# Will this change to a Trainium2 kernel pass its check?

The kernel runs 3 model parts in a row (retnet, t5enc, opt) on the 8 cores of one Trainium2 chip. It is written with Tile and Bass and kept as a source tree under src/, which a build step joins into one file. The check builds it, runs it in the instruction-level simulator with the race detector on, and compares the outputs with a reference. The source before the change passes.

## The change

~~~diff
--- a/src/common/costs.py
+++ b/src/common/costs.py
@@ -3,7 +3,8 @@
 WARM_SPARE = 300
 PE_FLOOR = 60
 EVACUATE = 1400
-SEND = 2600
-PER_COLUMN = 11.5
+SOURCE = 900
+SEND = 1500
+PER_COLUMN = 11.0
 PACE = 4000
 
--- a/src/common/exchange.py
+++ b/src/common/exchange.py
@@ -1,5 +1,5 @@
 from math import prod
-from src.common.costs import PER_COLUMN, SEND
+from src.common.costs import PER_COLUMN, SEND, SOURCE
 from src.common.dims import CORES, J, KT, P
 from src.common.env import BF, F32
 GROUPS = [list(range(CORES))]
@@ -23,21 +23,22 @@
         names += [*self.rows] + [f"o{i}{c}" for i in range(len(env.outs)) for c in range(CHUNKS)]
         self.cc = ctx.enter_context(env.tc.collective(replica_groups=GROUPS, sems=len(names), shared_outs=every))
         self.slots = dict(zip(names, self.cc.sems))
-    def send(self, dst, src, slot, **pattern):
+    def send(self, dst, src, slot, after=SOURCE, **pattern):
         inc = self.cc.remote_dma_broadcast_einops(dst, src, remote_sem=self.slots[slot], **pattern)
         columns = prod(src.shape[1:]) / (CORES if "rearrange" in pattern else 1)
-        self.env.fabric = max(self.env.fabric, self.env.now + SEND / 2) + PER_COLUMN * columns
+        self.env.fabric = max(self.env.fabric, self.env.now + after) + PER_COLUMN * columns
         self.cc.wait_inc(self.slots[slot], inc, acquire=[dst])
+        return self.env.fabric + SEND
     def feature_view(self, place):
         return place.cut(self.features[place.buffer][:], KT, place.pad)
     def part_view(self, place, j):
         tile = self.parts[place.buffer][:, j, :, :]
         return place.cut(tile.rearrange("p r t -> p (r t)"), CORES)
-    def gather(self, place, j, src):
+    def gather(self, place, j, src, after):
         dst = self.feature_view(place).rearrange("p (r j) t -> p r j t", j=J)[:, :, j, 0 : place.n]
-        self.send(dst, src, f"h{place.slot}{j}", repeat=GATHER)
+        return self.send(dst, src, f"h{place.slot}{j}", after, repeat=GATHER)
     def swap(self, place, j, src):
-        self.send(self.part_view(place, j), src, f"r{place.slot}{j}", rearrange=SWAP)
+        return self.send(self.part_view(place, j), src, f"r{place.slot}{j}", rearrange=SWAP)
     def gather_rows(self, place, src, kind="s"):
         m, n = src.shape[1:]
         slot = f"{kind}{place.slot}"
--- a/src/common/linear.py
+++ b/src/common/linear.py
@@ -1,3 +1,7 @@
+from src.common.dims import J, KT
+ARRIVAL = sorted(range(KT), key=lambda k: k % J)
+def by_arrival(pairs):
+    return [pairs[k] for k in ARRIVAL] if len(pairs) == KT else pairs
 def accumulate(env, out, pairs):
     last = len(pairs) - 1
     for i, (lhsT, rhs) in enumerate(pairs):
@@ -6,7 +10,7 @@
     for m in tiles:
         yield from env.stream.wait(weight.pieces(m))
         bank = env.bank(area)
-        accumulate(env, bank[:, 0:width], list(zip(weight.columns(m), moving, strict=True)))
+        accumulate(env, bank[:, 0:width], by_arrival(list(zip(weight.columns(m), moving, strict=True))))
         evacuate(m, bank[:, 0:width])
         yield 0
 def tiles_by_token(env, area, tokens, weight, width, blocks, evacuate):
@@ -14,7 +18,7 @@
     for i, block in enumerate(blocks):
         bank = env.bank(area)
         out = bank[0 : block.size, 0:width]
-        accumulate(env, out, list(zip(tokens(block), weight.rows(), strict=True)))
+        accumulate(env, out, by_arrival(list(zip(tokens(block), weight.rows(), strict=True))))
         evacuate(i, block, out)
         yield 0
 
--- a/src/common/project.py
+++ b/src/common/project.py
@@ -1,4 +1,4 @@
-from src.common.costs import EVACUATE, PER_COLUMN, SEND
+from src.common.costs import EVACUATE
 from src.common.dims import CORES, J, P
 from src.common.env import ALU, BF
 from src.common.evac import copy
@@ -9,22 +9,21 @@
     yield from env.stream.wait(weight.names)
     if env.in_partial:
         yield lambda: not env.in_partial
-    env.in_partial, parts = True, []
+    env.in_partial, parts, arrivals = True, [], []
     for j in range(J):
         out = env.tile(f"part_{j}", [P, CORES, n], BF)
         yield from tiles_by_feature(
             env, "wide", weight, moving, range(j, J * CORES, J), n,
             lambda m, bank: copy(env, out[:, m // J, :], bank),
         )
-        env.exchange.swap(place, j, out[:])
+        arrivals.append(env.exchange.swap(place, j, out[:]))
         parts.append(out)
     env.stream.done(*weight.names)
     if sums:
         yield EVACUATE
         sums(parts)
     env.in_partial = False
-def arrival(chunk):
-    return EVACUATE + SEND + PER_COLUMN * chunk.size
+    return arrivals
 def collect(env, place, j):
     parts = env.exchange.part_view(place, j)
     bank = env.bank("wide")
--- a/src/common/residual.py
+++ b/src/common/residual.py
@@ -2,32 +2,36 @@
 from src.common.costs import EVACUATE
 from src.common.dims import J, P
 from src.common.env import ALU, BF
-from src.common.weave import Soon
+from src.common.weave import Soon, until
+GAINED = 1400
 def send_gained(env, place, x, gain, j, chunk):
     out = env.tile(f"send_{place.slot}", [P, chunk.size], BF)
     env.nc.vector.tensor_scalar(out[:], x, env.vectors.column(gain, j), None, ALU.mult)
-    env.exchange.gather(place, j, out[:])
-def send(env, place, x, gain, eps, chunk):
-    for j in range(J - 1):
-        send_gained(env, place, x[:, j, :], gain, j, chunk)
-    scale = yield from send_squares(env, place, x, eps, chunk)
-    send_gained(env, place, x[:, J - 1, :], gain, J - 1, chunk)
-    yield project.arrival(chunk)
-    return scale
+    return env.exchange.gather(place, j, out[:], GAINED)
 def send_squares(env, place, x, eps, chunk, kind="s"):
     tiles = stats.squares(env, x, chunk)
     yield Soon(EVACUATE)
     row = stats.sum_rows(env, tiles, chunk)
     return stats.Scale(env, env.exchange.gather_rows(place, row[:], kind), eps, chunk)
-def add_and_send(env, place, before, after, gain, eps, chunk):
-    yield Soon(project.arrival(chunk))
+def finish(env, place, x, gain, eps, chunk):
+    scale = yield from send_squares(env, place, x, eps, chunk)
+    arrival = send_gained(env, place, x[:, J - 1, :], gain, J - 1, chunk)
+    yield until(env, arrival)
+    return scale
+def send(env, place, x, gain, eps, chunk):
+    for j in range(J - 1):
+        send_gained(env, place, x[:, j, :], gain, j, chunk)
+    return (yield from finish(env, place, x, gain, eps, chunk))
+def add_and_send(env, place, arrivals, before, after, gain, eps, chunk):
     for j in range(J):
+        yield Soon(until(env, arrivals[j]))
         project.add(env, after[:, j, :], before[:, j, :], project.collect(env, place, j))
         if j < J - 1:
             send_gained(env, place, after[:, j, :], gain, j, chunk)
-            yield Soon(0)
-    scale = yield from send_squares(env, place, after[:], eps, chunk)
-    send_gained(env, place, after[:, J - 1, :], gain, J - 1, chunk)
-    yield project.arrival(chunk)
-    return scale
+    return (yield from finish(env, place, after[:], gain, eps, chunk))
+def add(env, place, arrivals, before, out, bias=None):
+    for j in range(J):
+        yield Soon(until(env, arrivals[j]))
+        total, column = project.collect(env, place, j), bias and env.vectors.column(bias, j)
+        project.add(env, out[:, j, :], before[:, j, :], total, column)
 
--- a/src/common/stats.py
+++ b/src/common/stats.py
@@ -19,7 +19,7 @@
     return bank[:, 0 : chunk.size]
 def squares(env, x, chunk):
     square = env.tile(f"square_{chunk.index}", [P, J, chunk.size], BF)
-    env.nc.scalar.activation(square[:], x, ACT.Square)
+    env.nc.vector.tensor_tensor(square[:], x, x, ALU.mult)
     return [square[:, j, :] for j in range(J)]
 class Scale:
     def __init__(self, env, every, eps, chunk):
--- a/src/opt/layer.py
+++ b/src/opt/layer.py
@@ -2,7 +2,7 @@
 from src.common.dims import J, P
 from src.common.env import BF, F32
 from src.common.exchange import Place
-from src.common.weave import Soon
+from src.common.weave import until
 from src.opt import attention, config, mlp, norm, qkv
 from src.opt.mask import Mask
 class Layers:
@@ -22,8 +22,7 @@
             if j < J - 1:
                 stream.send(j, f"opt{i}.g_{which}", centred)
         scale = yield from residual.send_squares(env, stream.place, centred[:], config.EPS, c, "v")
-        stream.send(J - 1, f"opt{i}.g_{which}", centred)
-        yield project.arrival(c)
+        yield until(env, stream.send(J - 1, f"opt{i}.g_{which}", centred))
         return h, scale
     def attend(self, i, h, scale, stream, c):
         env, folded = self.env, self.folded[i, "a"]
@@ -36,13 +35,8 @@
         mix = yield from attention.run(env, folded, self.mask, q, self.keys[i], self.values[i], c)
         self.attended += 1
         moving = [mix[:, j, :] for j in range(mix.shape[1])]
-        yield from project.partial(env, f"opt{i}.o", moving, 2, stream.place, c, stream.part_sums(f"opt{i}.b_o"))
-    def add(self, stream, after, bias, c):
-        yield Soon(project.arrival(c))
-        stream.update_mean()
-        for j in range(J):
-            total = project.collect(self.env, stream.place, j)
-            project.add(self.env, after[:, j, :], stream.x[:, j, :], total, self.env.vectors.column(bias, j))
+        sums = stream.part_sums(f"opt{i}.b_o")
+        return (yield from project.partial(env, f"opt{i}.o", moving, 2, stream.place, c, sums))
     def line(self, c, before):
         env = self.env
         self.mask = self.mask or Mask(env)
@@ -51,18 +45,17 @@
         for i in range(config.LAYERS):
             yield lambda: len(self.keys[i]) == c.index
             h, scale = yield from self.norm(i, "a", qkv.TILES, stream, c)
-            yield from self.attend(i, h, scale, stream, c)
-            yield from self.add(stream, stream.x, f"opt{i}.b_o", c)
+            arrivals = yield from self.attend(i, h, scale, stream, c)
+            yield from residual.add(env, stream.place, arrivals, stream.x, stream.x, f"opt{i}.b_o")
+            yield from stream.update_mean()
             h, scale = yield from self.norm(i, "m", config.HIDDEN_TILES, stream, c)
             sums = stream.part_sums(f"opt{i}.b_down")
             last = i + 1 == config.LAYERS
-            yield from mlp.run(env, i, h, self.folded[i, "m"], scale, None if last else sums, stream.place, c)
+            sums = None if last else sums
+            arrivals = yield from mlp.run(env, i, h, self.folded[i, "m"], scale, sums, stream.place, c)
+            after = env.tile(f"opt_out_{c.index}", [P, J, c.size], BF) if last else stream.x
+            yield from residual.add(env, stream.place, arrivals, stream.x, after, f"opt{i}.b_down")
             if not last:
-                yield from self.add(stream, stream.x, f"opt{i}.b_down", c)
-        yield Soon(project.arrival(c))
-        out = env.tile(f"opt_out_{c.index}", [P, J, c.size], BF)
-        for j in range(J):
-            total, bias = project.collect(env, stream.place, j), env.vectors.column(f"opt{i}.b_down", j)
-            project.add(env, out[:, j, :], stream.x[:, j, :], total, bias)
-        yield from output.deliver(env, out, c, 2, project.arrival(c))
+                yield from stream.update_mean()
+        yield from output.deliver(env, after, c, 2, 5_000)
 
--- a/src/opt/mlp.py
+++ b/src/opt/mlp.py
@@ -22,5 +22,5 @@
     env.stream.done(*weight.names)
     yield EVACUATE
     moving = [hidden[:, m, :] for m in range(config.HIDDEN_TILES)]
-    yield from partial(env, f"opt{layer}.down", moving, 2, place, chunk, sums)
+    return (yield from partial(env, f"opt{layer}.down", moving, 2, place, chunk, sums))
 
--- a/src/opt/norm.py
+++ b/src/opt/norm.py
@@ -4,7 +4,7 @@
 from src.common.linear import accumulate
 from src.common.residual import send_gained
 from src.common.stats import sum_rows, total
-from src.common.weave import Soon
+from src.common.weave import Soon, until
 ROWS = SEND + EVACUATE
 class Stream:
     def __init__(self, env, before, place, chunk):
@@ -21,6 +21,7 @@
     def send_sums(self, tiles):
         row = sum_rows(self.env, tiles, self.chunk)
         self.sums = self.env.exchange.gather_rows(self.place, row[:])
+        self.arrival = self.env.fabric + SEND
     def part_sums(self, bias):
         def send(parts):
             env, shape = self.env, [P, self.chunk.size]
@@ -28,13 +29,14 @@
             self.send_sums(tiles + [env.vectors.exact(bias, j).broadcast_to(shape) for j in range(J)])
         return send
     def update_mean(self):
+        yield Soon(until(self.env, self.arrival))
         v = self.env.nc.vector
         sums = total(self.env, self.sums, self.chunk)
         v.scalar_tensor_tensor(self.mean[:], sums, 1.0 / D, self.mean[:], ALU.mult, ALU.add)
     def centre(self, j, centred):
         self.env.nc.vector.tensor_tensor(centred[:, j, :], self.x[:, j, :], self.mean[:], ALU.subtract)
     def send(self, j, gain, centred):
-        send_gained(self.env, self.place, centred[:, j, :], gain, j, self.chunk)
+        return send_gained(self.env, self.place, centred[:, j, :], gain, j, self.chunk)
 class Folded:
     def __init__(self, env, norm_bias, tiles):
         self.env, self.columns = env, env.tile("opt_folded", [P, tiles], F32)
--- a/src/retnet/inputs.py
+++ b/src/retnet/inputs.py
@@ -14,7 +14,7 @@
         env.nc.sync.dma_start(out=rows[:], in_=x[b.start : b.stop, :])
         out.append(rows)
     return out
-def turn(env, every, chunk, blocks):
+def turn(env, every, chunk, blocks, between):
     nc = env.nc
     squares = env.tile(f"ret_cols_{chunk.index}", [P, len(blocks)], F32)
     for i, (b, rows) in enumerate(zip(chunk.blocks, blocks)):
@@ -24,16 +24,20 @@
             turned = transpose_blocks(env, "wide", [rows[:, q * P : (q + 1) * P] for q in range(k, k + HALF)])
             gain = env.vectors.columns("ret.g_a", k, HALF).unsqueeze(2).broadcast_to([P, HALF, P])
             nc.vector.tensor_tensor(every[:, k : k + HALF, b.here], turned, gain, ALU.mult)
-            yield 0
+            yield between
     scale = env.tile(f"ret_cols_{chunk.index}", [P, len(blocks)], F32)
     inverse_root(env, scale[:], squares[:], 1.0 / D, config.EPS)
     yield EVACUATE
     return scale
-def own_features(env, chunk, core):
+def load_own(env, chunk, core):
+    rows = env.tile(f"ret_own_{chunk.index}", [P, len(chunk.blocks), FS], BF)
+    x = env.ins["retnet_x"][chunk.start : chunk.stop, bass.ds(core * FS, FS)]
+    env.nc.gpsimd.dma_start(out=rows[:], in_=x.rearrange("(b p) f -> p b f", p=P))
+    return rows
+def own_features(env, chunk, own):
     out = env.tile(f"res_{chunk.index}", [P, J, chunk.size], F32)
-    for b in chunk.blocks:
-        rows = env.tile("ret_own", [P, FS], BF)
-        env.nc.gpsimd.dma_start(out=rows[:], in_=env.ins["retnet_x"][b.start : b.stop, bass.ds(core * FS, FS)])
+    for i, b in enumerate(chunk.blocks):
+        rows = own[:, i, :]
         turned = transpose_blocks(env, "small", [rows[:, j * P : (j + 1) * P] for j in range(J)])
         copy(env, out[:, :, b.here], turned)
     return out
--- a/src/retnet/layer.py
+++ b/src/retnet/layer.py
@@ -2,52 +2,63 @@
 from src.common.dims import J, P
 from src.common.env import BF
 from src.common.exchange import Place
-from src.common.weave import Soon
 from src.retnet import config, inputs, mlp, qkvg, retention, tables
+BETWEEN = 4000
 class Layer:
     def __init__(self, env):
         self.env = env
-        self.rows = {config.CHUNKS[0]: inputs.load_blocks(env, config.CHUNKS[0])}
+        first, second = config.CHUNKS
+        self.rows = {first: inputs.load_blocks(env, first)}
         env.vectors.load(env.nc.scalar)
-        self.angle_rows = tables.load_angles(env)
+        angle_rows = tables.load_angles(env)
         env.stream.start()
+        self.rows[second] = inputs.load_blocks(env, second)
         env.vectors.turn()
-        self.angles, self.fade, self.core = None, None, None
+        self.angle_rows, self.angles, self.fade, self.res, self.turned = angle_rows, None, None, {}, {}
         self.keys, self.values, self.mixed = [], [], set()
-    def prepare(self):
-        self.core = self.env.nc.gpsimd.partition_id()
-        self.fade = tables.fade(self.env)
-        self.env.consts.more(self.env)
-    def more_vectors(self):
-        for _ in self.env.vectors.groups[1:]:
-            self.env.vectors.load(self.env.nc.gpsimd)
-        yield 20_000
-        for _ in self.env.vectors.groups[1:]:
-            self.env.vectors.turn()
-            yield 0
+    def place(self, c):
+        return Place(c, c.index, c.index)
+    def inputs(self):
+        env = self.env
+        first, second = config.CHUNKS
+        views = {c: env.exchange.feature_view(self.place(c)) for c in config.CHUNKS}
+        scale = yield from inputs.turn(env, views[first], first, self.rows[first], 0)
+        self.angles = tables.angles(env, self.angle_rows)
+        self.turned[first] = views[first], scale
+        core = env.nc.gpsimd.partition_id()
+        own = {c: inputs.load_own(env, c, core) for c in config.CHUNKS}
+        for _ in env.vectors.groups[1:]:
+            env.vectors.load(env.nc.gpsimd)
+        yield 3 * BETWEEN
+        scale = yield from inputs.turn(env, views[second], second, self.rows[second], BETWEEN)
+        self.turned[second] = views[second], scale
+        fade = tables.start_fade(env)
+        yield BETWEEN
+        self.fade = tables.finish_fade(env, fade)
+        for c in config.CHUNKS:
+            self.res[c] = inputs.own_features(env, c, own[c])
+            yield BETWEEN
+        env.consts.more(env)
+        for _ in env.vectors.groups[1:]:
+            env.vectors.turn()
+            yield BETWEEN
     def line(self, c, hand_over):
-        env, place = self.env, Place(c, c.index, c.index)
-        h = env.exchange.feature_view(place)
-        yield lambda: len(self.keys) == c.index
-        rows = self.rows.get(c) or inputs.load_blocks(env, c)
-        scale = yield from inputs.turn(env, h, c, rows)
-        self.angles = self.angles or tables.angles(env, self.angle_rows)
+        env, place = self.env, self.place(c)
+        yield lambda: len(self.keys) == c.index and c in self.turned
+        h, scale = self.turned[c]
         cos, sin = tables.scaled_angles(env, self.angles[c], stats.along_rows(env, scale, c), c)
         q, k, val, gate = yield from qkvg.run(env, h, scale, cos, sin, c)
-        if self.fade is None:
-            self.prepare()
         self.keys.append(k)
         self.values.append(val)
-        res = inputs.own_features(env, c, self.core)
+        yield lambda: self.fade is not None and c in self.res
         mix = yield from retention.run(env, q, self.keys, self.values, gate, self.fade, c)
         self.mixed.add(c)
-        yield from project.partial(env, "ret.o", [mix[:, e, :] for e in range(config.KV_TILES)], 2, place, c)
-        scale = yield from residual.add_and_send(env, place, res, res, "ret.g_m", config.EPS, c)
-        yield from mlp.run(env, h, scale, place, c)
-        yield Soon(project.arrival(c))
+        moving, res = [mix[:, e, :] for e in range(config.KV_TILES)], self.res[c]
+        arrivals = yield from project.partial(env, "ret.o", moving, 2, place, c)
+        scale = yield from residual.add_and_send(env, place, arrivals, res, res, "ret.g_m", config.EPS, c)
+        arrivals = yield from mlp.run(env, h, scale, place, c)
         out = env.tile(f"out_{c.index}", [P, J, c.size], BF)
-        for j in range(J):
-            project.add(env, out[:, j, :], res[:, j, :], project.collect(env, place, j))
+        yield from residual.add(env, place, arrivals, res, out)
         hand_over(out)
         yield 40_000
         yield from output.deliver(env, out, c, 0, 20_000)
--- a/src/retnet/mlp.py
+++ b/src/retnet/mlp.py
@@ -17,5 +17,6 @@
     yield from tiles_by_feature(env, "lin", up, moving, range(config.HIDDEN_TILES), n, evacuate)
     env.stream.done(*up.names)
     yield EVACUATE
-    yield from partial(env, "ret.down", [hidden[:, m, :] for m in range(config.HIDDEN_TILES)], 2, place, chunk)
+    moving = [hidden[:, m, :] for m in range(config.HIDDEN_TILES)]
+    return (yield from partial(env, "ret.down", moving, 2, place, chunk))
 
--- a/src/retnet/plan.py
+++ b/src/retnet/plan.py
@@ -11,14 +11,14 @@
         (f"ret_k_{c}", 1536, 1),
         (f"ret_val_{c}", 3072, 1),
         (f"ret_gate_{c}", 3072, 1),
-        Shared([(f"ret_mix_{c}", 2048, 3)], [(f"ret_hid_{c}", 3072, 1)]),
+        Shared([(f"ret_mix_{c}", 2048, 3)], [(f"ret_hid_{c}", 3072, 1)], [(f"ret_own_{c}", 1536, 1)]),
         (f"ret_cols_{c}", 32, 4),
     ]
 AREAS = [
     *_line(0, 3),
     Shared(_line(1, 6), [("trig_rows", 1536, 2)]),
     ("ret_fade", 3072, 1),
-    Shared([("ret_gated", 1024, 2)], [("ret_own", 512, 3)]),
+    ("ret_gated", 1024, 2),
     ("ret_bn", 32, 4),
     Shared([("ret_turn", 1536, 4)], [("x_junk", 4096, 1)], [("fade_gap", 3072, 1)]),
 ]
--- a/src/retnet/tables.py
+++ b/src/retnet/tables.py
@@ -27,7 +27,7 @@
         env.nc.vector.tensor_tensor(tile[:], table[:], along, ALU.mult)
         out.append(tile)
     return out
-def fade(env):
+def start_fade(env):
     nc = env.nc
     decay = env.tile("ret_bn", [P, 1], BF)
     nc.gpsimd.dma_start(out=decay[:], in_=env.ins["retnet_log_decay"][0:1].partition_broadcast(P))
@@ -38,6 +38,9 @@
     out = env.tile("ret_fade", [P, config.TOKENS], F32)
     nc.vector.tensor_scalar(out[:], gap[:], 0.0, None, ALU.max)
     nc.scalar.activation(out[:], out[:], ACT.Exp, scale=decay32[:])
+    return out
+def finish_fade(env, out):
+    nc = env.nc
     nc.vector.tensor_scalar(out[:], out[:], config.KEY_SCALE, None, ALU.mult)
     nc.gpsimd.affine_select(
         out[:], out[:], pattern=[[1, config.TOKENS]], compare_op=ALU.is_ge, fill=0.0, base=0, channel_multiplier=-1
--- a/src/schedule.py
+++ b/src/schedule.py
@@ -18,6 +18,6 @@
     start = (1, CHUNKS[0])
     three = [line(third, c, None, start, lambda l, x, _, c=c: l.line(c, x)) for c in OPT_CHUNKS]
     named = lambda name, lines: [(f"{name} {i}", one) for i, one in enumerate(lines)]
-    groups = [named("opt", three), named("retnet", one), named("t5enc", two), [("vectors", first.more_vectors())]]
+    groups = [[("inputs", first.inputs())], named("opt", three), named("retnet", one), named("t5enc", two)]
     Weaver(env, env.stream.pace, env.stream.hurry).run(groups)
 
--- a/src/t5enc/attention.py
+++ b/src/t5enc/attention.py
@@ -8,7 +8,8 @@
     plan = attention.Plan("t5", lambda b: config.CHUNKS, bias, wide=True, ahead=1, every=1700)
     out = env.tile(f"t5_mixT_{chunk.index}", [P, heads.TILES, chunk.size], BF)
     finish = lambda tile, bank: copy(env, out[:, tile, :], bank)
-    yield from attention.run(env, plan, q, keys, values, chunk, finish)
+    inputs = ([tiles[c] for c in config.CHUNKS] for tiles in (keys, values))
+    yield from attention.run(env, plan, q, *inputs, chunk, finish)
     yield EVACUATE
     return out
 
--- a/src/t5enc/layer.py
+++ b/src/t5enc/layer.py
@@ -2,33 +2,30 @@
 from src.common.dims import J, P
 from src.common.env import BF, F32
 from src.common.exchange import Place
-from src.common.weave import Soon
 from src.t5enc import attention, config, mlp, qkv
 from src.t5enc.bias import Bias
 class Layer:
     def __init__(self, env, may_load):
-        self.env, self.bias, self.keys, self.values = env, Bias(env, may_load), [], []
+        self.env, self.bias, self.keys, self.values = env, Bias(env, may_load), {}, {}
         self.attended, self.left = set(), len(config.CHUNKS)
     def line(self, c, before, hand_over):
         env, place = self.env, Place(c, c.index, c.index)
         h = env.exchange.feature_view(place)
-        scale = yield from residual.send(env, place, before, "t5.g_a", config.EPS, c)
+        scale = yield from residual.send(env, place, before[:], "t5.g_a", config.EPS, c)
         q, k, val = yield from qkv.run(env, h, scale, c)
-        self.keys.append(k)
-        self.values.append(val)
+        self.keys[c], self.values[c] = k, val
         yield lambda: len(self.keys) == len(config.CHUNKS) and len(self.attended) == c.index and self.bias.ready()
         mix = yield from attention.run(env, self.bias, q, self.keys, self.values, c)
         self.attended.add(c)
-        yield from project.partial(env, "t5.o", [mix[:, i, :] for i in range(mix.shape[1])], 2, place, c)
+        moving = [mix[:, i, :] for i in range(mix.shape[1])]
+        arrivals = yield from project.partial(env, "t5.o", moving, 2, place, c)
         res = env.tile(f"res_{c.index}", [P, J, c.size], F32)
-        scale = yield from residual.add_and_send(env, place, before, res, "t5.g_m", config.EPS, c)
-        yield from mlp.run(env, h, scale, place, c)
+        scale = yield from residual.add_and_send(env, place, arrivals, before, res, "t5.g_m", config.EPS, c)
+        arrivals = yield from mlp.run(env, h, scale, place, c)
         self.left -= 1
         env.t5_done = self.left == 0
-        yield Soon(project.arrival(c))
         out = env.tile(f"out_{c.index}", [P, J, c.size], BF)
-        for j in range(J):
-            project.add(env, out[:, j, :], res[:, j, :], project.collect(env, place, j))
+        yield from residual.add(env, place, arrivals, res, out)
         hand_over(out)
         yield 40_000
         yield from output.deliver(env, out, c, 1, 20_000)
--- a/src/t5enc/mlp.py
+++ b/src/t5enc/mlp.py
@@ -1,7 +1,7 @@
 from src.common.costs import EVACUATE
 from src.common.dims import KT, P
 from src.common.env import ACT, ALU, BF, F32
-from src.common.linear import accumulate
+from src.common.linear import accumulate, by_arrival
 from src.common.project import partial
 from src.common.weights import Columns
 from src.t5enc import config, plan
@@ -15,7 +15,7 @@
         for weight in (gate, up):
             yield from env.stream.wait(weight.pieces(m))
             bank = env.bank("lin")
-            accumulate(env, bank[:, 0:n], list(zip(weight.columns(m), moving)))
+            accumulate(env, bank[:, 0:n], by_arrival(list(zip(weight.columns(m), moving))))
             pre = env.tile("t5_pre", [P, n], F32)
             nc.vector.tensor_tensor(pre[:], bank[:, 0:n], scale.line(), ALU.mult)
             banks.append(pre)
@@ -24,5 +24,5 @@
         yield 0
     env.stream.done(*gate.names, *up.names)
     yield 2 * EVACUATE
-    yield from partial(env, "t5.down", [hidden[:, m, :] for m in range(config.HIDDEN_TILES)], 2, place, chunk)
+    return (yield from partial(env, "t5.down", [hidden[:, m, :] for m in range(config.HIDDEN_TILES)], 2, place, chunk))
 
~~~

## Review

The diff turns the t5 keys and values from lists into dictionaries, and moves ret_own into the area shared by ret_mix and ret_hid. This look starts from those names: which lines read or write keys, values, ret_own, ret_mix, ret_hid, and which lines guard them?

~~~text
$ grep -rnE 'keys|values|ret_own|ret_mix|ret_hid|\.attended' src
src/retnet/headnorm.py:16:        out = self.env.tile(f"ret_mix_{self.index}", [P, config.DV], F32)
src/retnet/layer.py:16:        self.keys, self.values, self.mixed = [], [], set()
src/retnet/layer.py:31:        yield lambda: len(self.keys) == c.index
src/retnet/layer.py:39:        self.keys.append(k)
src/retnet/layer.py:40:        self.values.append(val)
src/retnet/layer.py:42:        mix = yield from retention.run(env, q, self.keys, self.values, gate, self.fade, c)
src/retnet/inputs.py:35:        rows = env.tile("ret_own", [P, FS], BF)
src/retnet/mlp.py:11:    hidden = env.tile(f"ret_hid_{chunk.index}", [P, config.HIDDEN_TILES, n], BF)
src/retnet/plan.py:8:            [(f"ret_mixT_{c}", 3072, 1)],
src/retnet/plan.py:14:        Shared([(f"ret_mix_{c}", 2048, 3)], [(f"ret_hid_{c}", 3072, 1)]),
src/retnet/plan.py:21:    Shared([("ret_gated", 1024, 2)], [("ret_own", 512, 3)]),
src/retnet/retention.py:9:def faded_scores(env, q, keys, fade, chunk):
src/retnet/retention.py:13:        k, kb = keys[r * P // chunk.size], r * P % chunk.size
src/retnet/retention.py:25:def run(env, q, keys, values, gate, fade, chunk):
src/retnet/retention.py:26:    scores = yield from faded_scores(env, q, keys, fade, chunk)
src/retnet/retention.py:28:    out = env.tile(f"ret_mixT_{chunk.index}", [P, config.KV_TILES, chunk.size], BF)
src/retnet/retention.py:32:        bank = env.bank("ret_mix")
src/retnet/retention.py:35:            pairs.append((scores[:, r, b.here], values[r // len(blocks)][:, r % len(blocks), :]))
src/schedule.py:14:            yield lambda: after in made and (layer is not third or len(second.attended) == len(CHUNKS))
src/common/consts.py:15:    def epsilons(self, env, values):
src/common/consts.py:17:        for value in values:
src/common/attention.py:15:def scores(env, plan, q, keys, head, b):
src/common/attention.py:23:        env.matmul(out, q[rows, tile, b.here], keys[s][rows, tile, 0 : segment.size], True, extra is None)
src/common/attention.py:43:def mix(env, plan, turned, values, tile, chunk):
src/common/attention.py:51:                bank[heads.rows(head), columns], heads.weights(values[s], i, head, block),
src/common/attention.py:55:def run(env, plan, q, keys, values, chunk, finish):
src/common/attention.py:66:            finish(tile, mix(env, plan, turned[tile], values, tile, chunk))
src/common/attention.py:71:                view, n = scores(env, plan, q, keys, tile * PAIR + half, b)
src/common/exchange.py:21:        every = [t[:] for t in (*self.features, *self.parts, *self.rows.values())] + [t[:, :] for t in self.met]
src/common/softmax.py:4:def weights(env, area, scores, rows, keys):
src/common/softmax.py:9:    out = env.tile(area, [P, keys], BF)
src/layout.py:69:    "ret_mix": (4, 1, 2),
src/build.py:68:        self.imports = list(dict.fromkeys([m for m, _, _ in self.names.values()] + list(self.modules.values())))
src/build.py:170:    for m in LOADED.values():
src/opt/layer.py:10:        self.env, self.mask, self.attended = env, None, 0
src/opt/layer.py:11:        self.keys, self.values = ([[] for _ in range(config.LAYERS)] for _ in range(2))
src/opt/layer.py:33:        self.keys[i].append(k)
src/opt/layer.py:34:        self.values[i].append(val)
src/opt/layer.py:35:        yield lambda: self.attended == 2 * i + c.index
src/opt/layer.py:36:        mix = yield from attention.run(env, folded, self.mask, q, self.keys[i], self.values[i], c)
(56 lines in all)
~~~

The diff's hunk of src/t5enc/attention.py hands the t5 keys and values to attention.run, and the list shows that lines 23 and 51 of src/common/attention.py index them by s. The diff moves ret_own from line 21 of src/retnet/plan.py to line 14, beside ret_mix and ret_hid. This look, from the hit on common/attention.py, asks: does s count segments in chunk order, so that tiles ordered by config.CHUNKS match it?

~~~text
$ cat -n src/common/attention.py | sed -n '1,80p'
1	from collections import deque
2	from src.common import heads
3	from src.common.dims import P
4	from src.common.env import BF
5	from src.common.evac import copy
6	from src.common.softmax import weights
7	from src.common.transpose import transpose_blocks
8	from src.common.weave import until
9	WEIGHTS = 3200
10	PAIR = 2
11	class Plan:
12	    def __init__(self, name, segments, bias, wide, ahead, every):
13	        self.scores, self.weights, self.turned = f"{name}_scores", f"{name}_exp", f"{name}_turned"
14	        self.segments, self.bias, self.wide, self.ahead, self.every = segments, bias, wide, ahead, every
15	def scores(env, plan, q, keys, head, b):
16	    rows, tile = heads.rows(head), head // PAIR
17	    segments, at = plan.segments(b), 0
18	    bank = env.bank(plan.scores, [P, len(segments) if plan.wide else 1, 512])
19	    for s, segment in enumerate(segments):
20	        out = bank[0 : b.size, s, 0 : segment.size] if plan.wide else bank[0 : b.size, 0, at : at + segment.size]
21	        at += segment.size
22	        extra = plan.bias(head, b, segment.start, segment.size)
23	        env.matmul(out, q[rows, tile, b.here], keys[s][rows, tile, 0 : segment.size], True, extra is None)
24	        if extra is not None:
25	            lhsT, rhs, columns = extra
26	            env.matmul(out[:, columns], lhsT, rhs, False, True)
27	    total = sum(s.size for s in segments)
28	    return bank[0 : b.size, :, 0 : segments[0].size] if plan.wide else bank[0 : b.size, 0, 0:total], total
29	def key_blocks(plan, b):
30	    out, at = [], 0
31	    for s, segment in enumerate(plan.segments(b)):
32	        for i, block in enumerate(segment.blocks):
33	            out.append((s, i, block, at + block.at))
34	        at += segment.size
35	    return out
36	def turn(env, plan, weight, turned, b):
37	    blocks = key_blocks(plan, b)
38	    for size in sorted({block.size for _, _, block, _ in blocks}, reverse=True):
39	        same = [(i, at) for i, (_, _, block, at) in enumerate(blocks) if block.size == size]
40	        out = transpose_blocks(env, "turned", [weight[0 : b.size, at : at + size] for _, at in same])
41	        step = same[1][0] - same[0][0] if len(same) > 1 else 1
42	        copy(env, turned[0:size, same[0][0] : same[-1][0] + 1 : step, b.here], out)
43	def mix(env, plan, turned, values, tile, chunk):
44	    bank, blocks = env.bank("lin"), key_blocks(plan, chunk.blocks[-1])
45	    for n, (s, i, block, _) in enumerate(blocks):
46	        sees = next(b for b in chunk.blocks if any(k[2] == block for k in key_blocks(plan, b)))
47	        columns = slice(sees.at, chunk.size)
48	        for half in range(PAIR):
49	            head = tile * PAIR + half
50	            env.matmul(
51	                bank[heads.rows(head), columns], heads.weights(values[s], i, head, block),
52	                turned[0 : block.size, half, n, columns], n == 0, n == len(blocks) - 1,
53	            )
54	    return bank[:, 0 : chunk.size]
55	def run(env, plan, q, keys, values, chunk, finish):
56	    most = len(key_blocks(plan, chunk.blocks[-1]))
57	    pending, turned, ready = deque(), {}, 0.0
58	    def advance():
59	        (tile, half, b), weight, ready = pending.popleft()
60	        yield until(env, ready)
61	        if tile not in turned:
62	            turned[tile] = env.tile(plan.turned, [P, PAIR, most, chunk.size], BF)
63	        turn(env, plan, weight, turned[tile][:, half], b)
64	        yield 0
65	        if half == PAIR - 1 and b == chunk.blocks[-1]:
66	            finish(tile, mix(env, plan, turned[tile], values, tile, chunk))
67	            yield 0
68	    for tile in range(heads.TILES):
69	        for b in chunk.blocks:
70	            for half in range(PAIR):
71	                view, n = scores(env, plan, q, keys, tile * PAIR + half, b)
72	                ready = max(ready + plan.every, env.now + WEIGHTS)
73	                pending.append(((tile, half, b), weights(env, plan.weights, view, b.size, n), ready))
74	                yield 0
75	                if len(pending) > plan.ahead:
76	                    yield from advance()
77	    while pending:
78	        yield from advance()
~~~

The printed lines of the list do not name src/t5enc/layer.py; the diff fills keys and values by chunk there. This look, from that hunk of the diff, asks: what does the line pass as before to residual.send in the source before the change, and what must hold before attention reads keys and values?

~~~text
$ cat -n src/t5enc/layer.py | sed -n '1,40p'
1	from src.common import output, project, residual
2	from src.common.dims import J, P
3	from src.common.env import BF, F32
4	from src.common.exchange import Place
5	from src.common.weave import Soon
6	from src.t5enc import attention, config, mlp, qkv
7	from src.t5enc.bias import Bias
8	class Layer:
9	    def __init__(self, env, may_load):
10	        self.env, self.bias, self.keys, self.values = env, Bias(env, may_load), [], []
11	        self.attended, self.left = set(), len(config.CHUNKS)
12	    def line(self, c, before, hand_over):
13	        env, place = self.env, Place(c, c.index, c.index)
14	        h = env.exchange.feature_view(place)
15	        scale = yield from residual.send(env, place, before, "t5.g_a", config.EPS, c)
16	        q, k, val = yield from qkv.run(env, h, scale, c)
17	        self.keys.append(k)
18	        self.values.append(val)
19	        yield lambda: len(self.keys) == len(config.CHUNKS) and len(self.attended) == c.index and self.bias.ready()
20	        mix = yield from attention.run(env, self.bias, q, self.keys, self.values, c)
21	        self.attended.add(c)
22	        yield from project.partial(env, "t5.o", [mix[:, i, :] for i in range(mix.shape[1])], 2, place, c)
23	        res = env.tile(f"res_{c.index}", [P, J, c.size], F32)
24	        scale = yield from residual.add_and_send(env, place, before, res, "t5.g_m", config.EPS, c)
25	        yield from mlp.run(env, h, scale, place, c)
26	        self.left -= 1
27	        env.t5_done = self.left == 0
28	        yield Soon(project.arrival(c))
29	        out = env.tile(f"out_{c.index}", [P, J, c.size], BF)
30	        for j in range(J):
31	            project.add(env, out[:, j, :], res[:, j, :], project.collect(env, place, j))
32	        hand_over(out)
33	        yield 40_000
34	        yield from output.deliver(env, out, c, 1, 20_000)
~~~

Lines 19 to 23 and 31 to 35 show that s is the position in plan.segments, and line 19 of t5enc/layer.py waits for both chunks. Open hazards: fixed places of second-chunk rows against trig_rows, ret_own against ret_mix, banks, fabric order, dict keys. From src/retnet/plan.py line 14: who shares those bytes?

~~~text
$ cat -n src/retnet/plan.py | sed -n '1,40p'
1	from src.common.arena import Shared
2	from src.common.weights import by_columns, by_rows, rows
3	def _line(c, blocks):
4	    return [
5	        Shared(
6	            [(f"ret_angles_{c}", 768, 2), (f"ret_cos_{c}", 1536, 1), (f"ret_sin_{c}", 1536, 1)],
7	            [(f"ret_faded_{c}", blocks * 768, 1)],
8	            [(f"ret_mixT_{c}", 3072, 1)],
9	        ),
10	        (f"ret_q_{c}", 1536, 1),
11	        (f"ret_k_{c}", 1536, 1),
12	        (f"ret_val_{c}", 3072, 1),
13	        (f"ret_gate_{c}", 3072, 1),
14	        Shared([(f"ret_mix_{c}", 2048, 3)], [(f"ret_hid_{c}", 3072, 1)]),
15	        (f"ret_cols_{c}", 32, 4),
16	    ]
17	AREAS = [
18	    *_line(0, 3),
19	    Shared(_line(1, 6), [("trig_rows", 1536, 2)]),
20	    ("ret_fade", 3072, 1),
21	    Shared([("ret_gated", 1024, 2)], [("ret_own", 512, 3)]),
22	    ("ret_bn", 32, 4),
23	    Shared([("ret_turn", 1536, 4)], [("x_junk", 4096, 1)], [("fade_gap", 3072, 1)]),
24	]
25	EARLY = [("x_rows", 4096, 3)]
26	def loads(ins):
27	    w = {k.removeprefix("retnet_w_"): v for k, v in ins.items() if k.startswith("retnet_w_")}
28	    return (
29	        by_columns("ret.q", w["q"], [256])
30	        + by_columns("ret.k", w["k"], [256])
31	        + by_rows("ret.v", w["v"], 8)
32	        + by_rows("ret.g", w["g"], 8)
33	        + by_rows("ret.o", w["o"], 2)
34	        + by_rows("ret.up", w["up"], 8)
35	        + by_rows("ret.down", w["down"], 2)
36	    )
37	def vectors(ins):
38	    return [(["ret.g_a"], rows(ins["retnet_g_a"])), (["ret.g_m"], rows(ins["retnet_g_m"]))]
~~~

The same first look put ret_own in src/retnet/inputs.py line 35. This look, from that hit and its hunk, asks: which tiles and queues do load_blocks and turn use, in what order, now that the second chunk's rows are loaded in the constructor?

~~~text
$ cat -n src/retnet/inputs.py | sed -n '1,42p'
1	from concourse import bass
2	from src.common.costs import EVACUATE
3	from src.common.dims import D, FS, J, KT, P
4	from src.common.env import ACT, ALU, BF, F32
5	from src.common.evac import copy
6	from src.common.roots import inverse_root
7	from src.common.transpose import transpose_blocks
8	from src.retnet import config
9	HALF = KT // 2
10	def load_blocks(env, chunk):
11	    x, out = env.ins["retnet_x"], []
12	    for b in chunk.blocks:
13	        rows = env.tile("x_rows", [P, x.shape[1]], BF)
14	        env.nc.sync.dma_start(out=rows[:], in_=x[b.start : b.stop, :])
15	        out.append(rows)
16	    return out
17	def turn(env, every, chunk, blocks):
18	    nc = env.nc
19	    squares = env.tile(f"ret_cols_{chunk.index}", [P, len(blocks)], F32)
20	    for i, (b, rows) in enumerate(zip(chunk.blocks, blocks)):
21	        junk = env.tile("x_junk", [P, rows.shape[1]], BF)
22	        nc.scalar.activation(junk[:], rows[:], ACT.Square, accum_out=squares[:, i : i + 1])
23	        for k in (0, HALF):
24	            turned = transpose_blocks(env, "wide", [rows[:, q * P : (q + 1) * P] for q in range(k, k + HALF)])
25	            gain = env.vectors.columns("ret.g_a", k, HALF).unsqueeze(2).broadcast_to([P, HALF, P])
26	            nc.vector.tensor_tensor(every[:, k : k + HALF, b.here], turned, gain, ALU.mult)
27	            yield 0
28	    scale = env.tile(f"ret_cols_{chunk.index}", [P, len(blocks)], F32)
29	    inverse_root(env, scale[:], squares[:], 1.0 / D, config.EPS)
30	    yield EVACUATE
31	    return scale
32	def own_features(env, chunk, core):
33	    out = env.tile(f"res_{chunk.index}", [P, J, chunk.size], F32)
34	    for b in chunk.blocks:
35	        rows = env.tile("ret_own", [P, FS], BF)
36	        env.nc.gpsimd.dma_start(out=rows[:], in_=env.ins["retnet_x"][b.start : b.stop, bass.ds(core * FS, FS)])
37	        turned = transpose_blocks(env, "small", [rows[:, j * P : (j + 1) * P] for j in range(J)])
38	        copy(env, out[:, :, b.here], turned)
39	    return out
~~~

The first look put the bank table with ret_mix at src/layout.py line 69. This look, from that hit, asks: how are areas placed and shared, and what do the SBUF and PSUM tables hold?

~~~text
$ cat -n src/layout.py | sed -n '1,80p'
1	from src.common.arena import stack
2	from src.opt import plan as opt
3	from src.opt.config import EPS as OPT_EPS
4	from src.retnet import plan as retnet
5	from src.t5enc import plan as t5enc
6	from src.t5enc.config import EPS as T5_EPS
7	LIMIT = 212_800
8	EPSILONS = (T5_EPS, OPT_EPS)
9	_COMMON = [
10	    ("zeros", 1024, 1),
11	    ("ones", 256, 1),
12	    ("ones32", 512, 1),
13	    ("ident", 256, 1),
14	    ("ident32", 512, 1),
15	    ("flip", 256, 1),
16	    ("flip32", 512, 1),
17	    ("vector_rows", 256, 2),
18	    ("vectors_0", 96, 1),
19	    ("vectors_1", 256, 1),
20	    ("vectors_2", 256, 1),
21	    ("exact_0", 64, 1),
22	    ("exact_1", 128, 1),
23	    ("exact_2", 128, 1),
24	    ("eps", 32, 2),
25	    ("dev_rows_0", 768, 1),
26	    ("dev_rows_2", 768, 1),
27	    ("stat_rows_0", 1536, 1),
28	    ("stat_rows_1", 1536, 1),
29	    ("stat_rows_2", 1536, 1),
30	    ("stat_row", 1536, 2),
31	    ("square_0", 1536, 1),
32	    ("square_1", 1536, 1),
33	    ("root", 64, 6),
34	    ("column_0", 32, 1),
35	    ("column_1", 32, 1),
36	    ("top", 32, 16),
37	    ("diag", 512, 2),
38	    ("scale_0", 1536, 1),
39	    ("scale_1", 1536, 1),
40	    ("send_0", 768, 2),
41	    ("send_1", 768, 2),
42	    ("send_2", 384, 2),
43	    ("rows_out_0", 512, 3),
44	    ("rows_out_1", 512, 3),
45	    ("out_0", 1536, 1),
46	    ("out_1", 1536, 1),
47	    ("res_0", 3072, 1),
48	    ("res_1", 3072, 1),
49	    ("h_0", 12416, 1),
50	    ("h_1", 12416, 1),
51	    ("met_0", 12288, 1),
52	    ("met_1", 12288, 1),
53	]
54	_PARTS = [("part_0", 6144, 1), ("part_1", 6144, 1)]
55	SBUF, _at = stack(0, *_COMMON)
56	_parts, _end = stack(_at, *_PARTS)
57	_early, _early_end = stack(_at, *retnet.EARLY)
58	assert _early_end <= _end
59	_layers = [stack(_end, *areas) for areas in (retnet.AREAS, t5enc.AREAS, opt.AREAS)]
60	assert _layers[2][1] <= stack(_end, *t5enc.BEFORE_OPT)[1]
61	for _areas in (_parts, _early, *(areas for areas, _ in _layers)):
62	    SBUF |= _areas
63	LOWS = [_layers[0][1], max(_layers[0][1], _layers[1][1]), _layers[1][1]]
64	LOW_LATE = _layers[2][1]
65	BANKS = {
66	    "lin": (0, 1, 2),
67	    "wide": (2, 1, 4),
68	    "ret_scores": (2, 1, 2),
69	    "ret_mix": (4, 1, 2),
70	    "t5_scores": (2, 2, 2),
71	    "opt_scores": (2, 1, 4),
72	    "turned": (6, 1, 1),
73	    "small": (7, 1, 1),
74	}
75	def add_loads(stream, ins, t5_done):
76	    for loads, low in zip((retnet.loads(ins), t5enc.loads(ins)), LOWS):
77	        stream.add(loads, low)
78	    loads = opt.loads(ins)
79	    stream.add(loads[: opt.EARLY], LOWS[-1])
80	    for load in loads[opt.EARLY :]:
~~~

src/retnet/plan.py line 25 gives x_rows three slots, and _line(1,6) shares bytes with trig_rows; src/retnet/inputs.py line 13 takes one slot per block. The second load in the constructor precedes every turn of the first. From env.tile and config.CHUNKS: how many tokens has a chunk, and where is tile rotation written?

~~~text
$ grep -rnE 'CHUNKS =|CHUNKS, |TOKENS =|^def (chunks|cut|split|stack)|class (Chunk|Block|Segment|Arena|Shared|Env)|def tile\(|dataclass|x_rows|trig_rows|def bank\(|load_blocks|ensure_unblocked|release|def matmul\(|NamedTuple|\.place\b.*=|\binputs\b' src
src/retnet/config.py:2:TOKENS = 768
src/retnet/config.py:3:CHUNKS = chunks(TOKENS, 384)
src/retnet/layer.py:6:from src.retnet import config, inputs, mlp, qkvg, retention, tables
src/retnet/layer.py:10:        self.rows = {config.CHUNKS[0]: inputs.load_blocks(env, config.CHUNKS[0])}
src/retnet/layer.py:32:        rows = self.rows.get(c) or inputs.load_blocks(env, c)
src/retnet/layer.py:33:        scale = yield from inputs.turn(env, h, c, rows)
src/retnet/layer.py:41:        res = inputs.own_features(env, c, self.core)
src/retnet/inputs.py:10:def load_blocks(env, chunk):
src/retnet/inputs.py:13:        rows = env.tile("x_rows", [P, x.shape[1]], BF)
src/retnet/tables.py:11:        out.append(env.tile("trig_rows", [P, BLOCKS, P], BF))
src/retnet/plan.py:19:    Shared(_line(1, 6), [("trig_rows", 1536, 2)]),
src/retnet/plan.py:25:EARLY = [("x_rows", 4096, 3)]
src/common/arena.py:6:    def tile(self, shape, dtype, name):
src/common/arena.py:14:class Arena:
src/common/arena.py:20:    def tile(self, area, shape, dtype, name=None):
src/common/arena.py:22:    def bank(self, area, shape=(P, 512), dtype=mybir.dt.float32, name=None):
src/common/arena.py:24:class Shared:
src/common/arena.py:27:def stack(base, *rows):
src/common/dims.py:1:from dataclasses import dataclass
src/common/dims.py:10:@dataclass(frozen=True)
src/common/dims.py:11:class Block:
src/common/dims.py:21:@dataclass(frozen=True)
src/common/dims.py:22:class Chunk:
src/common/dims.py:32:def chunks(tokens, size):
src/common/stream.py:1:from dataclasses import dataclass
src/common/stream.py:10:@dataclass
src/common/weave.py:1:from dataclasses import dataclass
src/common/weave.py:6:@dataclass
src/common/env.py:8:class Env:
src/common/env.py:17:    def tile(self, area, shape, dtype=BF, name=None):
src/common/env.py:19:    def bank(self, area, shape=(128, 512), dtype=F32, name=None):
src/common/env.py:24:    def matmul(self, out, lhsT, rhs, start=True, stop=True):
src/common/weights.py:30:        self.place = [(n, c) for n, width in zip(self.names, widths) for c in range(0, width, P)]
src/common/exchange.py:6:CHUNKS, SLOTS = 2, 3
src/common/exchange.py:7:TOKENS = 384
src/opt/norm.py:11:        self.env, self.place, self.chunk = env, place, chunk
src/opt/config.py:2:TOKENS = 384
src/opt/config.py:3:CHUNKS = chunks(TOKENS, 192)
src/t5enc/config.py:2:TOKENS = 768
src/t5enc/config.py:3:CHUNKS = chunks(TOKENS, 384)
(41 lines in all)
~~~

src/retnet/config.py lines 2 and 3 give 384 tokens per chunk; block size is still to be seen in dims.py. Rotation lies in src/common/arena.py, from the hit at its line 6. Question: when does a new tile take a used slot?

~~~text
$ cat -n src/common/arena.py | sed -n '1,50p'
1	from concourse import mybir
2	from src.common.dims import BANK, P
3	class Area:
4	    def __init__(self, pool, base, slot, count):
5	        self.pool, self.base, self.slot, self.count, self.turn = pool, base, slot, count, 0
6	    def tile(self, shape, dtype, name):
7	        size = mybir.dt.size(dtype)
8	        for n in shape[1:]:
9	            size *= n
10	        assert size <= self.slot, (name, size, self.slot)
11	        at = self.base + self.turn % self.count * self.slot
12	        self.turn += 1
13	        return self.pool.tile(list(shape), dtype, name=name, offset=at)
14	class Arena:
15	    def __init__(self, tc, ctx, sbuf, banks):
16	        self.pool = pool = ctx.enter_context(tc.sbuf_pool(name="arena", bufs=1))
17	        psum = ctx.enter_context(tc.psum_pool(name="banks", bufs=1))
18	        self.sbuf = {k: Area(pool, *v) for k, v in sbuf.items()}
19	        self.banks = {k: Area(psum, first * BANK, width * BANK, n) for k, (first, width, n) in banks.items()}
20	    def tile(self, area, shape, dtype, name=None):
21	        return self.sbuf[area].tile(shape, dtype, name or area)
22	    def bank(self, area, shape=(P, 512), dtype=mybir.dt.float32, name=None):
23	        return self.banks[area].tile(shape, dtype, name or area)
24	class Shared:
25	    def __init__(self, *lists):
26	        self.lists = lists
27	def stack(base, *rows):
28	    out = {}
29	    for row in rows:
30	        if isinstance(row, Shared):
31	            stacks = [stack(base, *rows) for rows in row.lists]
32	            for areas, _ in stacks:
33	                out |= areas
34	            base = max(end for _, end in stacks)
35	            continue
36	        name, slot, count = row
37	        assert slot % 32 == 0, name
38	        out[name] = (base, slot, count)
39	        base += slot * count
40	    return out, base
~~~

The same grep listed the chunk and block classes in src/common/dims.py. This look, from that hit, asks: how many tokens has one block, are chunks hashable, and so how many x_rows slots does each load_blocks take?

~~~text
$ cat -n src/common/dims.py | sed -n '1,45p'
1	from dataclasses import dataclass
2	P = 128
3	CORES = 8
4	D = 2048
5	KT = D // P
6	FS = D // CORES
7	J = FS // P
8	BANK = 2048
9	EVERY = ("core_a", "core_b", "hbm")
10	@dataclass(frozen=True)
11	class Block:
12	    start: int
13	    size: int
14	    at: int
15	    @property
16	    def here(self):
17	        return slice(self.at, self.at + self.size)
18	    @property
19	    def stop(self):
20	        return self.start + self.size
21	@dataclass(frozen=True)
22	class Chunk:
23	    index: int
24	    start: int
25	    size: int
26	    @property
27	    def stop(self):
28	        return self.start + self.size
29	    @property
30	    def blocks(self):
31	        return [Block(self.start + at, min(P, self.size - at), at) for at in range(0, self.size, P)]
32	def chunks(tokens, size):
33	    return [Chunk(i, i * size, size) for i in range(tokens // size)]
~~~

arena.py lines 6 to 13 pass a fixed offset and rotate modulo the slot count; P is 128, so 384 tokens need three blocks, and the second load reuses all three x_rows offsets before turn reads them. From pool.tile with offset: how does the library treat an overlapped tile, and when is the old one released?

~~~text
$ grep -rnE 'offset.*(overlap|tile)|overlap.*(tile|offset|releas)|releas.*(last|use|read|tile|order)|last (use|access|reader)' docs
(library or docs, not printed)
~~~

The search pointed to docs/trainium-docs/programming-models/02-tile.md, lines 48 and 246: overlapping offset tiles get waits, and a release follows every accessor. Question: does reuse wait for users of the old tile that come later in the program?

~~~text
$ cat -n docs/trainium-docs/programming-models/02-tile.md | sed -n '44,64p'
(library or docs, not printed)
~~~

The arena look left open in which order one engine's queue is run. From nc.sync in inputs.py line 14 and the weight stream started in the constructor hunk: which engines start DMAs in src/, which could stand behind the second rows, and is the scheduler manual?

~~~text
$ grep -rnE 'dma_start\(|manual_schedule|\.sync\b|TileContext|tile_context|priority|def (start|wait|done|load|turn|pace|hurry)\b' src
src/main.py:34:        ctx.enter_context(tc.manual_schedule())
src/retnet/inputs.py:14:        env.nc.sync.dma_start(out=rows[:], in_=x[b.start : b.stop, :])
src/retnet/inputs.py:17:def turn(env, every, chunk, blocks):
src/retnet/inputs.py:36:        env.nc.gpsimd.dma_start(out=rows[:], in_=env.ins["retnet_x"][b.start : b.stop, bass.ds(core * FS, FS)])
src/retnet/tables.py:12:        env.nc.scalar.dma_start(out=out[-1][:], in_=env.ins[name].rearrange("(b p) f -> p b f", p=P))
src/retnet/tables.py:33:    nc.gpsimd.dma_start(out=decay[:], in_=env.ins["retnet_log_decay"][0:1].partition_broadcast(P))
src/common/output.py:34:                env.nc.gpsimd.dma_start(out=env.outs[index][chunk.start : chunk.stop, :], in_=rows)
src/common/stream.py:47:    def start(self):
src/common/stream.py:50:    def pace(self):
src/common/stream.py:57:    def hurry(self):
src/common/stream.py:82:            env.nc.sync.dma_start(out=load.tile[:], in_=load.source).then_inc(done, 16)
src/common/stream.py:88:    def wait(self, names):
src/common/stream.py:93:    def done(self, *names):
src/common/vectors.py:6:    def load(self, queue):
src/common/vectors.py:10:            queue.dma_start(out=raw[n : n + view.shape[0], :], in_=view)
src/common/vectors.py:15:    def turn(self):
src/common/attention.py:36:def turn(env, plan, weight, turned, b):
src/build.py:158:def load(name):
~~~

The lines did not show whether a ret_turn tile lives across a yield, nor which retnet files name consts. Both stay open, with the sync order behind the second rows. Question for the check: do reordered retnet inputs, sharing bytes by hand, still build and run with correct outputs?

## Verdict

1. t5 keys and values become dictionaries filled by whichever chunk comes first. common/attention.py lines 23 and 51 index by position in the segments. The new code rebuilds lists in config.CHUNKS order, and the guard at t5enc/layer.py line 19 waits for both chunks. Closed.
2. x_rows has three slots (retnet/plan.py 25); a chunk of 384 takes three with P 128 (dims.py). The constructor writes the second rows before the first are turned. Page line 48: the first write of a tile placed with offset= is held until earlier-written tiles on its bytes are no longer used. This closes the overwrite. What stands behind it on sync is open; a cycle seems unlikely.
3. x_rows shares bytes with part_0 and part_1 (layout.py 54 to 58). A part written before the second turn could lock. The new line waits for fade, set after the second turn, before retention and project.partial. Closed.
4. ret_own needs 3 x 512 = 1536 bytes and fits. ret_own_1 belongs to _line(1, 6), which is Shared with trig_rows, but it lies beyond the 3072 bytes of trig_rows. The line waits for c in res before retention allocates ret_mix. Closed.
5. by_arrival permutes pairs of a sum; accumulation stays whole. Closed.
6. x_junk, fade_gap and ret_turn share bytes (plan.py 23), now interleaved with line 0. Open; it weighs most, as a possible deadlock. consts.more now follows res: open.
The closed items outweigh the open ones, so a pass is likely.

Forecast: passes.

## The check

~~~text
tile_stack_retnet_t5enc_opt.py: 48 modules, 1696 lines
Relative error of output 0 in the simulator: 4.507e-03
Relative error of output 1 in the simulator: 6.098e-03
Relative error of output 2 in the simulator: 7.613e-03
1 passed
~~~

## What the pass rests on

The check answered that the changed kernel builds and passes on all three outputs. The diff rebuilds t5 keys and values in chunk order in t5enc/attention.py, where mixed-up order would pair scores with wrong bias. From the Weaver named in the schedule hunk: may the later t5 chunk project first?

~~~text
$ cat -n src/common/weave.py | sed -n '1,80p'
1	from dataclasses import dataclass
2	from typing import Any
3	SHORT = 5000
4	class Soon(float):
5	    pass
6	@dataclass
7	class Line:
8	    name: str
9	    line: Any
10	    wait: Any = 0.0
11	    soon: bool = False
12	class Weaver:
13	    def __init__(self, env, after_step, when_stuck):
14	        self.env, self.after_step, self.when_stuck = env, after_step, when_stuck
15	    def run(self, groups):
16	        groups = [[Line(name, line) for name, line in group] for group in groups]
17	        turn = [group[0] for group in groups]
18	        while any(groups):
19	            n, entry = self.choose(groups, turn)
20	            turn[n] = turn[n] if entry.soon else entry
21	            if not self.step(entry):
22	                groups[n].remove(entry)
23	            self.after_step()
24	    def step(self, entry):
25	        try:
26	            wait = next(entry.line)
27	        except StopIteration:
28	            return False
29	        entry.wait = wait if callable(wait) else self.env.now + wait
30	        entry.soon = isinstance(wait, Soon)
31	        return True
32	    def choose(self, groups, turn):
33	        env, timed = self.env, []
34	        while not timed:
35	            for group in groups:
36	                for entry in group:
37	                    if callable(entry.wait) and entry.wait():
38	                        entry.wait = env.now
39	            timed = [e for group in groups for e in group if not callable(e.wait)]
40	            if not timed and not self.when_stuck():
41	                raise RuntimeError(f"stuck: {[(e.name, e.wait.__qualname__) for group in groups for e in group]}")
42	        first = min(e.wait for e in timed)
43	        if first > env.now:
44	            env.keep_warm(first - env.now)
45	            env.now = first
46	        for n, group in enumerate(groups):
47	            for entry in group:
48	                if entry.soon and entry.wait <= env.now:
49	                    return n, entry
50	        second = None
51	        for n, group in enumerate(groups):
52	            ready = [e for e in group if e in timed and e.wait <= env.now]
53	            last = turn[n]
54	            if last in ready:
55	                return n, last
56	            keeps = last in group and last in timed and last.wait <= env.now + SHORT
57	            if ready and not keeps:
58	                return n, ready[0]
59	            if ready:
60	                second = second or (n, ready[0])
61	        return second
62	def until(env, time):
63	    return max(0.0, time - env.now)
~~~

The diff passes groups with the inputs line first and the t5enc lines last. This look, from that hunk, asks: what must hold before each t5 line starts, and can the line of the second chunk run ahead of the line of the first?

~~~text
$ cat -n src/schedule.py | sed -n '1,30p'
1	from src.common.weave import Weaver
2	from src.opt import layer as opt
3	from src.opt.config import CHUNKS as OPT_CHUNKS
4	from src.retnet import layer as retnet
5	from src.retnet.config import CHUNKS
6	from src.t5enc import layer as t5enc
7	def run(env):
8	    first = retnet.Layer(env)
9	    second = t5enc.Layer(env, lambda: len(first.mixed) == len(CHUNKS))
10	    third = opt.Layers(env)
11	    made = {}
12	    def line(layer, c, key, after, make):
13	        if after:
14	            yield lambda: after in made and (layer is not third or len(second.attended) == len(CHUNKS))
15	        yield from make(layer, made.get(after), lambda out: made.__setitem__(key, out))
16	    one = [line(first, c, (0, c), None, lambda l, _, give, c=c: l.line(c, give)) for c in CHUNKS]
17	    two = [line(second, c, (1, c), (0, c), lambda l, x, give, c=c: l.line(c, x, give)) for c in CHUNKS]
18	    start = (1, CHUNKS[0])
19	    three = [line(third, c, None, start, lambda l, x, _, c=c: l.line(c, x)) for c in OPT_CHUNKS]
20	    named = lambda name, lines: [(f"{name} {i}", one) for i, one in enumerate(lines)]
21	    groups = [[("inputs", first.inputs())], named("opt", three), named("retnet", one), named("t5enc", two)]
22	    Weaver(env, env.stream.pace, env.stream.hurry).run(groups)
~~~

The hunk of src/t5enc/attention.py builds inputs from config.CHUNKS and binds the bias function and segments there. This look, from that hunk, asks: do the keys come in the order of the segments?

~~~text
$ cat -n src/t5enc/attention.py | sed -n '1,20p'
1	from src.common import attention, heads
2	from src.common.costs import EVACUATE
3	from src.common.dims import P
4	from src.common.env import BF
5	from src.common.evac import copy
6	from src.t5enc import config
7	def run(env, bias, q, keys, values, chunk):
8	    plan = attention.Plan("t5", lambda b: config.CHUNKS, bias, wide=True, ahead=1, every=1700)
9	    out = env.tile(f"t5_mixT_{chunk.index}", [P, heads.TILES, chunk.size], BF)
10	    finish = lambda tile, bank: copy(env, out[:, tile, :], bank)
11	    inputs = ([tiles[c] for c in config.CHUNKS] for tiles in (keys, values))
12	    yield from attention.run(env, plan, q, *inputs, chunk, finish)
13	    yield EVACUATE
14	    return out
~~~

weave.py lines 54 to 61 pick lines by readiness, and schedule.py line 14 starts each t5 line once its own input is made, so those lines do not fix the order of the chunks. From attention.py line 11, which sorts the tiles by config.CHUNKS: does the outcome rest on that order?

Line 11 of src/t5enc/attention.py puts the key and value tiles in the order of config.CHUNKS, the order of the segments by which common/attention.py lines 23 and 51 index them and by which line 22 asks for the bias. The dictionaries are filled in the order in which the lines finish qkv. With tiles.values() in that fill order, a second chunk that finishes first puts its keys under the bias of the first. The kernel should then build and run, but output 1, and output 2 after it, should miss the reference.

~~~diff
--- a/src/t5enc/attention.py
+++ b/src/t5enc/attention.py
@@ -8,7 +8,7 @@
     plan = attention.Plan("t5", lambda b: config.CHUNKS, bias, wide=True, ahead=1, every=1700)
     out = env.tile(f"t5_mixT_{chunk.index}", [P, heads.TILES, chunk.size], BF)
     finish = lambda tile, bank: copy(env, out[:, tile, :], bank)
-    inputs = ([tiles[c] for c in config.CHUNKS] for tiles in (keys, values))
+    inputs = (list(tiles.values()) for tiles in (keys, values))
     yield from attention.run(env, plan, q, *inputs, chunk, finish)
     yield EVACUATE
     return out
~~~

Wrong values in output 1 and then output 2, likely, if the second t5 chunk stores its keys first; no race or deadlock. If the first chunk stores first, the check passes unchanged.

~~~text
tile_stack_retnet_t5enc_opt.py: 48 modules, 1696 lines
Relative error of output 0 in the simulator: 4.507e-03
Relative error of output 1 in the simulator: 2.485e-01
Relative error of output 2 in the simulator: 2.562e-01
E   AssertionError: relative error 2.484525e-01 > 2e-2 in output 1
E   assert 0.24845245752619888 < 0.02
1 failed
~~~

## Why

In the changed kernel, line 11 of src/t5enc/attention.py lists the t5 keys and values in the order of config.CHUNKS. src/common/attention.py takes keys[s] by segment position and asks plan.bias with the start of that segment, so a list in another order pairs scores with the wrong bias. With tiles.values() in place of that list, the kernel built and ran, but output 1 missed by 2.485e-01 and output 2 by 2.562e-01, while output 0 stayed at 4.507e-03. The order of filling is not printed. The runs do not isolate the bytes shared by x_rows, ret_own, x_junk and ret_turn, nor the moved consts.more. In these runs, t5 keys and values listed in segment order gave passing outputs, and the same tiles in the insertion order of the dictionaries gave wrong values.

Read before the verdict: src/common/attention.py:1-80, src/t5enc/layer.py:1-40, src/retnet/plan.py:1-40, src/retnet/inputs.py:1-42, src/layout.py:1-80, src/common/arena.py:1-50, src/common/dims.py:1-45, docs/trainium-docs/programming-models/02-tile.md:44-64.
